# Will this change to a Trainium2 kernel pass its check?

The kernel runs 3 model parts in a row (falcon3, mt5d, qwen306) on the 8 cores of one Trainium2 chip. It is written with Tile and Bass and kept as a source tree under src/, which a build step joins into one file. The check builds it, runs it in the instruction-level simulator with the race detector on, and compares the outputs with a reference. The source before the change passes.

## The change

~~~diff
--- a/src/common/consts.py
+++ b/src/common/consts.py
@@ -49,34 +49,35 @@
     def col(self, name):
         lo, hi = self.at[name]
         return self.cols[:, lo:hi]
+    def load_vector(self, k, batch, name, n, how):
+        lo, hi = self.at[name]
+        src = k.ins[name]
+        if how == "half":
+            for h in (0, 64):
+                batch.load(self.raw, self.raw[h:h + 64, lo:hi], src.rearrange("o p -> p o"))
+        elif how == "pairs":
+            batch.load(self.raw, self.raw[:, lo:hi].rearrange("p (c m) -> p c m", m=2), src.rearrange("(c p m) -> p c m", p=128, m=2))
+        else:
+            batch.load(self.raw, self.raw[:, lo:hi], src.rearrange(how, p=128))
     def load_first(self, k):
-        load, ins = k.small.load, k.ins
-        ident = load(self.ident_f, self.ident_f[:], self.tables["ident_f"][:, :])
-        cols = []
-        for name, n, how in COLS:
-            lo, hi = self.at[name]
-            if how == "half":
-                for h in (0, 64):
-                    cols.append(load(self.raw, self.raw[h:h + 64, lo:hi], ins[name].rearrange("o p -> p o")))
-            elif how == "pairs":
-                cols.append(load(self.raw, self.raw[:, lo:hi].rearrange("p (c m) -> p c m", m=2), ins[name].rearrange("(c p m) -> p c m", p=128, m=2)))
-            else:
-                cols.append(load(self.raw, self.raw[:, lo:hi], ins[name].rearrange(how, p=128)))
-            if name == "falcon3_g_m":
-                first = list(cols)
-        k.V.wait(ident)
+        b = k.batch[0]
+        b.load(self.ident_f, self.ident_f[:], self.tables["ident_f"][:, :])
+        for name, n, how in COLS[:2]:
+            self.load_vector(k, b, name, n, how)
+        k.V.wait(b.close())
         self.ident_in = k.V.up(k.dve.tensor_copy(self.ident[:], self.ident_f[:]))
-        k.V.wait(*first)
         self.gain_in = k.V.up(k.dve.tensor_copy(self.cols[:, 0:18], self.raw[:, 0:18]))
-        self.rest = cols
     def load_rest(self, k):
-        load = k.small.load
+        b = k.batch[2]
         for n in ("causal", "turn", "pair"):
-            load(getattr(self, n), getattr(self, n)[:], self.tables[n][:, :])
-        load(self.key_at, self.key_at[:], self.tables["key_at"][:, :].to_broadcast([128, 192]))
-        load(self.core, self.core[:], self.tables["core"][ds(k.rank, 1), :, :].rearrange("c p n -> (c p) n"))
+            b.load(getattr(self, n), getattr(self, n)[:], self.tables[n][:, :])
+        b.load(self.key_at, self.key_at[:], self.tables["key_at"][:, :].to_broadcast([128, 192]))
+        b.load(self.core, self.core[:], self.tables["core"][ds(k.rank, 1), :, :].rearrange("c p n -> (c p) n"))
+        for name, n, how in COLS[2:]:
+            self.load_vector(k, b, name, n, how)
+        self.rest_in = b.close()
     def finish(self, k):
-        k.V.wait(*self.rest)
+        k.V.wait(self.rest_in)
         k.V.up(k.dve.tensor_copy(self.cols[:, 18:56], self.raw[:, 18:56]))
     def fill(self, k):
         k.pool.memset(self.ones_f[:], 1.0)
--- a/src/common/kernel.py
+++ b/src/common/kernel.py
@@ -2,7 +2,7 @@
 from concourse import mybir
 from src.common.arena import BF16, Arena
 from src.common.lines import Line
-from src.common.stream import Stream
+from src.common.stream import Batch, Stream
 ACT = mybir.ActivationFunctionType
 ALU = mybir.AluOpType
 X = mybir.AxisListType.X
@@ -17,8 +17,8 @@
         self.pe, self.act, self.dve, self.pool, self.sp = nc.tensor, nc.scalar, nc.vector, nc.gpsimd, nc.sync
         self.arena = Arena(nc)
         self.bank = self.arena.bank
-        self.w = Stream(self, self.S, "w")
-        self.small = Stream(self, self.A, "c", 4)
+        self.w = Stream(self)
+        self.batch = [Batch(self, f"c{i}") for i in range(3)]
         self.y0_all = nc.dram_tensor("y0_all", [256, 2048], BF16)
         self.y1_all = nc.dram_tensor("y1_all", [192, 768], BF16)
         self.tail_all = nc.dram_tensor("tail_all", [256, 384], BF16)
--- a/src/common/stream.py
+++ b/src/common/stream.py
@@ -1,12 +1,12 @@
 from src.common.lines import Counter
-DEPTH = 6
+DEPTH = 4
 class Stream:
-    def __init__(self, k, line, name, depth=DEPTH):
-        self.k, self.line = k, line
-        self.slots = [Counter(k, f"{name}{i}") for i in range(depth)]
+    def __init__(self, k):
+        self.k, self.line = k, k.S
+        self.slots = [Counter(k, f"w{i}") for i in range(DEPTH)]
         self.i = 0
     def load(self, tensor, dst, src):
-        slot = self.slots[self.i % len(self.slots)]
+        slot = self.slots[self.i % DEPTH]
         self.i += 1
         self.line.wait((slot, slot.n))
         mark = slot.up(self.line.eng.dma_start(out=dst, in_=src), 16)
@@ -14,4 +14,14 @@
         return mark
     def hold(self, *marks):
         self.line.wait(*marks)
+class Batch:
+    def __init__(self, k, name):
+        self.k, self.count, self.tensors = k, Counter(k, name), {}
+    def load(self, tensor, dst, src):
+        self.count.up(self.k.act.dma_start(out=dst, in_=src), 16)
+        self.tensors[id(tensor)] = tensor
+    def close(self):
+        mark = (self.count, self.count.n)
+        self.k.section.finish(mark, *self.tensors.values())
+        return mark
 
--- a/src/falcon3/attention.py
+++ b/src/falcon3/attention.py
@@ -48,5 +48,5 @@
     k.section.finish(mixed(k, 1, p.rows[1]), p.mix[1])
     k.section.uses(p.p[1], p.pT[1], p.v, k.bank[3], k.bank[5], k.c.ident)
 def send(k, t):
-    k.x.gather(k.f.mix_all[:, t], k.f.mix[t][:], "R p f -> S p R f")
+    k.x.gather(k.f.mix_all[t][:], k.f.mix[t][:], "R p f -> S p R f")
 
--- a/src/falcon3/down.py
+++ b/src/falcon3/down.py
@@ -6,7 +6,7 @@
         b = k.bank[i % 4]
         k.P.wait(p.bank_free[i % 4])
         for j in range(8):
-            k.P.wait(p.hid_in[j])
+            k.P.wait(p.hid_in[j], p.down_in[j])
             mm = k.pe.matmul(b[:, 0:256], p.down[:, j, pairs(i)], p.hid[:, j, :], start=j == 0, stop=j == 7)
         full = k.P.up(mm)
         line, copy = (k.V, k.dve.tensor_copy) if i % 2 else (k.A, k.act.copy)
--- a/src/falcon3/ffn.py
+++ b/src/falcon3/ffn.py
@@ -5,25 +5,16 @@
     p, c = k.f, k.c
     b = k.bank[7 - t]
     col = p.small[:, 12 + t:13 + t]
-    mm = k.P.up(k.pe.matmul(b[:, 256 + t:257 + t], p.ssq_all[:, t, :], c.ones_f[0:8, 0:1], start=True, stop=True))
-    ready = norms.rsqrt(k, col, b[:, 256 + t:257 + t], DIM, mm)
+    mm = k.P.up(k.pe.matmul(b[:, 256:257], p.ssq_all[:, 128 * t:128 * t + 128], c.ones_f[0:8, 0:1], start=True, stop=True))
+    ready = norms.rsqrt(k, col, b[:, 256:257], DIM, mm)
     return norms.across(k, p.rbc[:, 128 * t:128 * t + 128], col, p.diag2, b, t, ready)
-def columns(p, tokens, j):
-    c, m = j // 2, j % 2
-    if tokens < 2:
-        return p.x1_all[:, tokens, c, 128 * m:128 * m + 128]
-    return p.x1_all[:, :, c, 128 * m:128 * m + 128]
-def gate_up(k, m, tokens, lo, hi, bank):
+def gate_up(k, m, t, group):
     p = k.f
-    b = k.bank[bank]
-    at, n = (128 * tokens, 128) if tokens < 2 else (0, 256)
     for i, w in enumerate((p.gate[m // 4], p.up[m // 4])):
-        for j in (*range(lo, hi, 2), *range(lo + 1, hi, 2)):
-            out = b[:, 256 * i + at:256 * i + at + n]
-            if tokens == 2:
-                out = out.rearrange("p (t n) -> p t n", t=2)
-            mm = k.pe.matmul(out, w[:, j, 128 * (m % 4):128 * (m % 4) + 128], columns(p, tokens, j),
-                             start=i == 0 and j == 0 and tokens != 1, stop=j == 15, skip_group_check=True)
+        out = k.bank[m][:, 256 * i + 128 * t:256 * i + 128 * t + 128]
+        for j in (*range(8 * group, 8 * group + 8, 2), *range(8 * group + 1, 8 * group + 8, 2)):
+            mm = k.pe.matmul(out, w[:, j, 128 * (m % 4):128 * (m % 4) + 128], p.x1_all[t][:, j // 2, 128 * (j % 2):128 * (j % 2) + 128],
+                             start=i == 0 and j == 0 and t == 0, stop=j == 15, skip_group_check=True)
     return mm
 def unit(k, m, bank, full, rows):
     p = k.f
@@ -40,26 +31,36 @@
     k.V.wait(th_in)
     k.V.wait(k.V.up(k.dve.scalar_tensor_tensor(th[:], th[:], 1.0, g[:, 0, :], ALU.add, ALU.mult)))
     return k.V.up(k.dve.scalar_tensor_tensor(p.hid[:, m, :], th[:], 0.5, g[:, 1, :], ALU.mult, ALU.mult))
-def run(k):
+def first_group(k, h, t):
+    k.P.wait(*k.f.ffn_in.get((h, 0), ()))
+    for m in range(4 * h, 4 * h + 4):
+        mm = gate_up(k, m, t, 0)
+    return mm
+def start(k):
     p = k.f
-    for m in range(4):
-        gate_up(k, m, 0, 0, 8, m)
-    rows = [factors(k, 0)]
-    for m in range(4):
-        gate_up(k, m, 1, 0, 8, m)
-    rows.append(factors(k, 1))
-    p.hid_in, ths, p.bank_free = [], [], {}
-    for m in range(8):
-        if m < 4:
-            full = p.half_done = k.P.up(gate_up(k, m, 2, 8, 16, m))
-        else:
-            k.P.wait(*rows)
-            full = k.P.up(gate_up(k, m, 2, 0, 16, m))
-        scaled, th = unit(k, m, m, full, rows)
+    p.hid_in, p.ths, p.bank_free, p.rows = [], [], {}, []
+    for t in range(2):
+        p.started = k.P.up(first_group(k, 0, t))
+        p.rows.append(factors(k, t))
+def second_group(k, h):
+    p = k.f
+    k.P.wait(*p.ffn_in[h, 1])
+    for m in range(4 * h, 4 * h + 4):
+        gate_up(k, m, 0, 1)
+        full = k.P.up(gate_up(k, m, 1, 1))
+        scaled, th = unit(k, m, m, full, p.rows)
         p.bank_free[m] = scaled
-        ths.append(th)
+        p.ths.append(th)
         if m:
-            p.hid_in.append(close(k, m - 1, ths[m - 1]))
-    p.hid_in.append(close(k, 7, ths[7]))
-    k.section.uses(*p.gate, *p.up, p.x1_all, p.ssq_all, p.small, p.rbc, p.diag2, *p.glu, *p.th, p.hid, *k.bank, k.c.ones_f, k.c.ident_f, k.c.eps)
+            p.hid_in.append(close(k, m - 1, p.ths[m - 1]))
+    return full
+def finish(k):
+    p = k.f
+    p.half_done = second_group(k, 0)
+    k.P.wait(*p.rows)
+    for t in range(2):
+        first_group(k, 1, t)
+    second_group(k, 1)
+    p.hid_in.append(close(k, 7, p.ths[7]))
+    k.section.uses(*p.gate, *p.up, *p.x1_all, p.ssq_all, p.small, p.rbc, p.diag2, *p.glu, *p.th, p.hid, *k.bank, k.c.ones_f, k.c.ident_f, k.c.eps)
 
--- a/src/falcon3/front.py
+++ b/src/falcon3/front.py
@@ -38,7 +38,7 @@
     for t, bank in enumerate((7, 2)):
         rows = norms.across(k, p.rbc[:, 128 * t:128 * t + 128], p.small[:, t:t + 1], p.diag, k.bank[bank], t, p.factors_in)
     b = k.bank[3].bitcast(BF16)
-    k.P.wait(*p.turn_in, p.xT_in[7])
+    k.P.wait(p.first_in, p.xT_in[7])
     for i, src in enumerate((p.cos_rows, p.sin_rows)):
         for t in range(2):
             full = k.pe.transpose(b[:, 256 * i + 128 * t:256 * i + 128 * t + 128], src[:, t, :], c.ident[:])
--- a/src/falcon3/load.py
+++ b/src/falcon3/load.py
@@ -1,5 +1,4 @@
 from src.common.kernel import ds
-CONST = ("falcon3_cos", "falcon3_sin")
 def x(k):
     src = k.ins["falcon3_x"].rearrange("(t p) d -> p t d", p=128)
     p = k.f
@@ -15,27 +14,25 @@
         for h in range(2):
             for n in names:
                 p.w_in[n].append(paired(k, getattr(p, "w" + n), "falcon3_w_" + n, 4 * h, 4 * h + 4))
-def turn_rows(k):
-    p = k.f
-    p.turn_in = [k.small.load(dst, dst[:], k.ins[name].rearrange("(t p) d -> p t d", p=128))
-                 for dst, name in ((p.cos_rows, "falcon3_cos"), (p.sin_rows, "falcon3_sin"))]
-def own_columns(k):
-    p = k.f
+def first(k):
+    p, b = k.f, k.batch[1]
+    for dst, name in ((p.cos_rows, "falcon3_cos"), (p.sin_rows, "falcon3_sin")):
+        b.load(dst, dst[:], k.ins[name].rearrange("(t p) d -> p t d", p=128))
     own = k.ins["falcon3_x"][:, ds(k.rank * 256, 256)]
-    p.own_in = k.small.load(p.x_own, p.x_own[:], own.rearrange("(t p) d -> p t d", p=128))
+    b.load(p.x_own, p.x_own[:], own.rearrange("(t p) d -> p t d", p=128))
+    p.first_in = b.close()
 def wo(k):
-    paired(k, k.f.wo, "falcon3_w_o", 0, 8)
-def gate_up(k, h, groups=1):
-    p = k.f
-    n = 8 // groups
-    for g in range(groups):
-        for tensor, name in ((p.gate[h], "falcon3_w_gate"), (p.up[h], "falcon3_w_up")):
-            src = k.ins[name].rearrange("(c p m) n -> p c m n", p=128, m=2)
-            dst = tensor[:].rearrange("p (c m) n -> p c m n", m=2)
-            for m in range(2):
-                k.w.load(tensor, dst[:, n * g:n * g + n, m, :], src[:, n * g:n * g + n, m, 512 * h:512 * h + 512])
+    for h in range(2):
+        paired(k, k.f.wo, "falcon3_w_o", 4 * h, 4 * h + 4)
+def gate_up(k, h, group):
+    p, c = k.f, slice(4 * group, 4 * group + 4)
+    marks = p.ffn_in[h, group] = []
+    for tensor, name in ((p.gate[h], "falcon3_w_gate"), (p.up[h], "falcon3_w_up")):
+        src = k.ins[name].rearrange("(c p m) n -> p c m n", p=128, m=2)
+        dst = tensor[:].rearrange("p (c m) n -> p c m n", m=2)
+        for m in range(2):
+            marks.append(k.w.load(tensor, dst[:, c, m, :], src[:, c, m, 512 * h:512 * h + 512]))
 def down(k):
     src = k.ins["falcon3_w_down"].rearrange("(k p) n -> p k n", p=128)
-    for lo, hi in ((0, 768), (768, 1408), (1408, 2048)):
-        k.w.load(k.f.down, k.f.down[:, :, lo:hi], src[:, :, lo:hi])
+    k.f.down_in = [k.w.load(k.f.down, k.f.down[:, j, :], src[:, j, :]) for j in range(8)]
 
--- a/src/falcon3/plan.py
+++ b/src/falcon3/plan.py
@@ -3,6 +3,7 @@
 EARLY = (F_FRONT, F_FRONT)
 class Plan:
     def __init__(self, a):
+        self.ffn_in = {}
         A = a.region("A")
         self.x_rows = A.take("f_x_rows", [128, 2, 2048], BF16, EARLY)
         self.xT = A.take("f_xT", [128, 16, 256], BF16, EARLY)
@@ -15,10 +16,10 @@
             self.up.append(B.take(f"f_up{h}", [128, 16, 512], BF16, (F_FRONT, last)))
         self.down = a.region("C").take("f_down", [128, 8, 2048], BF16, (F_FRONT, M_QKV))
         E = a.region("E")
-        self.mix_all = E.take("f_mix_all", [128, 2, 8, 256], BF16, (F_ATT, F_WO2))
-        self.x1_all = E.take("f_x1_all", [128, 2, 8, 256], BF16, (F_WO, F_FFN2))
+        self.mix_all = [E.take(f"f_mix_all{t}", [128, 8, 256], BF16, (F_ATT, F_WO2)) for t in range(2)]
+        self.x1_all = [E.take(f"f_x1_all{t}", [128, 8, 256], BF16, (F_WO, F_FFN2)) for t in range(2)]
         self.x1_own = E.take("f_x1_own", [128, 8, 64], BF16, (F_WO2, M_SELF))
-        self.ssq_all = E.take("f_ssq_all", [8, 2, 128], F32, (F_WO, F_FFN))
+        self.ssq_all = E.take("f_ssq_all", [8, 256], F32, (F_WO, F_FFN))
         self.part_in = a.region("E", 0).take("f_part_in", [128, 8, 512], BF16, (F_DOWN, M_SELF))
         self.part = a.region("E", 8).take("f_part", [128, 8, 512], BF16, (F_DOWN, M_QKV))
         self.junk = a.region("E", 8).take("f_junk", [128, 2048], BF16, EARLY)
@@ -39,7 +40,7 @@
         self.x1g = [W.take(f"f_x1g{t}", [128, 256], BF16, (F_WO, F_FFN)) for t in range(2)]
         self.sq = [W.take(f"f_sq{t}", [128, 256], BF16, (F_WO, F_WO2)) for t in range(2)]
         self.x1b = W.take("f_x1b", [128, 8, 64], BF16, (F_WO, F_FFN))
-        self.ssq = [W.take(f"f_ssq{t}", [1, 128], F32, (F_WO, F_FFN)) for t in range(2)]
+        self.ssq = W.take("f_ssq", [1, 256], F32, (F_WO, F_FFN))
         self.diag2 = W.take("f_diag2", [128, 2, 128], F32, (F_WO, F_FFN))
         T = a.region("S", 16, 5)
         self.s = [T.take(f"f_s{t}", [128, 256], F32, (F_ATT, F_ATT)) for t in range(2)]
--- a/src/falcon3/wo.py
+++ b/src/falcon3/wo.py
@@ -5,7 +5,7 @@
 def own_x(k):
     p = k.f
     b = k.bank[6].bitcast(BF16)
-    k.P.wait(p.v_in, p.own_in)
+    k.P.wait(p.v_in, p.first_in)
     for m in range(2):
         for t in range(2):
             full = k.pe.transpose(b[:, 256 * m + 128 * t:256 * m + 128 * t + 128], p.x_own[:, t, pairs(m)], k.c.ident[:])
@@ -17,26 +17,29 @@
     b = k.bank[t]
     for m in range(2):
         for j in range(16):
-            mm = k.pe.matmul(b[:, 128 * m:128 * m + 128], p.wo[:, j, pairs(m)], p.mix_all[:, t, j // 2, 128 * (j % 2):128 * (j % 2) + 128],
+            mm = k.pe.matmul(b[:, 128 * m:128 * m + 128], p.wo[:, j, pairs(m)], p.mix_all[t][:, j // 2, 128 * (j % 2):128 * (j % 2) + 128],
                              start=j == 0 and m == 0, stop=j == 15, skip_group_check=True)
     half = slice(128 * t, 128 * t + 128)
     k.V.wait(k.P.up(mm))
-    x1 = k.V.up(k.dve.tensor_tensor(p.x1f[t][:], b[:, 0:256].rearrange("p (m n) -> p m n", m=2), p.x_ownT[:, :, half], ALU.add))
-    p.x1_in = x1
-    k.A.wait(x1)
-    sq = k.A.up(k.act.activation(p.sq[t][:], p.x1f[t][:].rearrange("p m n -> p (m n)"), ACT.Square))
+    p.x1_in = k.V.up(k.dve.tensor_tensor(p.x1f[t][:], b[:, 0:256].rearrange("p (m n) -> p m n", m=2), p.x_ownT[:, :, half], ALU.add))
     gain = c.col("falcon3_g_m").unsqueeze(2).to_broadcast([128, 2, 128])
-    k.V.wait(x1)
+    k.V.wait(p.x1_in)
     gained = k.V.up(k.dve.tensor_tensor(p.x1g[t][:].rearrange("p (m n) -> p m n", m=2), p.x1f[t][:], gain, ALU.mult))
-    k.P.wait(sq)
-    for m in range(2):
-        mm = k.pe.matmul(k.bank[2 + t][0:1, 0:128], c.ones[:, 0:1], p.sq[t][:, 128 * m:128 * m + 128], start=m == 0, stop=m == 1)
+    k.A.wait(p.x1_in)
+    p.sq_in = k.A.up(k.act.activation(p.sq[t][:], p.x1f[t][:].rearrange("p m n -> p (m n)"), ACT.Square))
+    k.section.finish(gained, p.x1g[t])
+    k.section.uses(p.wo, p.mix_all[t], p.x1f[t], p.sq[t], p.x_ownT, b, c.cols)
+def squares(k):
+    p = k.f
+    b = k.bank[2]
+    k.P.wait(p.sq_in)
+    for t in range(2):
+        for m in range(2):
+            mm = k.pe.matmul(b[0:1, 128 * t:128 * t + 128], k.c.ones[:, 0:1], p.sq[t][:, 128 * m:128 * m + 128],
+                             start=t == 0 and m == 0, stop=m == 1, skip_group_check=True)
     k.A.wait(k.P.up(mm))
-    ssq = k.A.up(k.act.copy(p.ssq[t][:], k.bank[2 + t][0:1, 0:128]))
-    s = k.section
-    s.finish(gained, p.x1g[t])
-    s.finish(ssq, p.ssq[t])
-    s.uses(p.wo, p.mix_all, p.x1f[t], p.sq[t], p.x_ownT, k.bank[t], k.bank[2 + t], c.cols, c.ones)
+    k.section.finish(k.A.up(k.act.copy(p.ssq[:], b[0:1, 0:256])), p.ssq)
+    k.section.uses(*p.sq, b, k.c.ones)
 def residual(k):
     p = k.f
     dst = p.x1b[:].rearrange("p s (m n) -> p m s n", m=2)
@@ -48,9 +51,9 @@
     k.section.finish(k.G.up(last), p.x1b)
     k.section.uses(*p.x1f)
 def send(k, t):
-    p = k.f
-    k.x.gather(p.x1_all[:, t], p.x1g[t][:], "R p f -> S p R f")
-    k.x.gather(p.ssq_all[:, t], p.ssq[t][:], "R p f -> S (R p) f")
+    k.x.gather(k.f.x1_all[t][:], k.f.x1g[t][:], "R p f -> S p R f")
+def send_squares(k):
+    k.x.gather(k.f.ssq_all[:], k.f.ssq[:], "R p f -> S (R p) f")
 def send_residual(k):
     k.x.scatter(k.f.x1_own[:], k.f.x1b[:], "R p S f -> S p R f")
 
--- a/src/mt5d/load.py
+++ b/src/mt5d/load.py
@@ -4,20 +4,25 @@
     k.w.load(p.mem, p.mem[0:32, 1, :], ins["mt5d_mem"][128:160, :])
     plain(k, p.wck, "w_ck")
     plain(k, p.wcv, "w_cv")
-def plain(k, dst, name):
-    k.w.load(dst, dst[:], k.ins["mt5d_" + name].rearrange("(k p) n -> p k n", p=128))
-def paired(k, dst, name):
+def plain(k, dst, name, pieces=1):
+    src = k.ins["mt5d_" + name].rearrange("(k p) n -> p k n", p=128)
+    n = dst.shape[1] // pieces
+    for i in range(pieces):
+        k.w.load(dst, dst[:, n * i:n * i + n], src[:, n * i:n * i + n])
+def paired(k, dst, name, pieces=1):
     src = k.ins["mt5d_" + name].rearrange("(c p m) n -> p c (m n)", p=128, m=2)
-    k.w.load(dst, dst[:].rearrange("p (c m) n -> p c (m n)", m=2), src)
+    n = 3 // pieces
+    for i in range(pieces):
+        k.w.load(dst, dst[:].rearrange("p (c m) n -> p c (m n)", m=2)[:, n * i:n * i + n], src[:, n * i:n * i + n])
 def first(k):
     for n in ("q", "k", "v"):
-        paired(k, getattr(k.m, "w" + n), "w_" + n)
+        paired(k, getattr(k.m, "w" + n), "w_" + n, 3)
 def second(k):
-    plain(k, k.m.wo, "w_o")
-    paired(k, k.m.wcq, "w_cq")
+    plain(k, k.m.wo, "w_o", 3)
+    paired(k, k.m.wcq, "w_cq", 3)
 def third(k):
     p = k.m
-    plain(k, p.wco, "w_co")
+    plain(k, p.wco, "w_co", 3)
     paired(k, p.gate, "w_gate")
     paired(k, p.up, "w_up")
     plain(k, p.down, "w_down")
--- a/src/qwen306/load.py
+++ b/src/qwen306/load.py
@@ -3,7 +3,7 @@
     k.w.load(dst, dst[:].rearrange("p (c m) n -> p c (m n)", m=2), src)
 def past(k, dst, name):
     src = k.ins[name].rearrange("b o (t p) d -> p (b o t) d", p=128)
-    return [k.w.load(dst, dst[:, 4 * h:4 * h + 4].rearrange("p b t d -> p (b t) d"), src[:, 16 * h:16 * h + 16, :]) for h in range(4)]
+    return [k.w.load(dst, dst[:, 2 * h:2 * h + 2].rearrange("p b t d -> p (b t) d"), src[:, 8 * h:8 * h + 8, :]) for h in range(8)]
 def keys(k):
     past(k, k.q.k_rows, "qwen306_k_past")
 def front(k):
--- a/src/schedule.py
+++ b/src/schedule.py
@@ -9,41 +9,46 @@
 def falcon3(k):
     with Section(k):
         k.c.fill(k)
-        k.rank = k.act.partition_id()
         load.x(k)
         k.c.load_first(k)
-        load.turn_rows(k)
-        load.own_columns(k)
+        k.rank = k.act.partition_id()
+        load.first(k)
         k.c.load_rest(k)
         load.qkv(k)
         load.wo(k)
-        load.gate_up(k, 0, 2)
-        load.gate_up(k, 1)
-        load.down(k)
+        load.gate_up(k, 0, 0)
         front.run(k)
+        k.c.finish(k)
         attention.first(k)
         wo.own_x(k)
-        k.c.finish(k)
         k.section.uses(*k.c.all, k.c.raw)
     attention.send(k, 0)
     with Section(k):
         attention.second(k)
-        m_load.first(k)
-        m_load.memory(k)
     attention.send(k, 1)
     for t in range(2):
         with Section(k):
             wo.run(k, t)
-            if t:
-                wo.residual(k)
         wo.send(k, t)
+    with Section(k):
+        wo.squares(k)
+        wo.residual(k)
+    wo.send_squares(k)
     wo.send_residual(k)
     with Section(k):
-        ffn.run(k)
+        ffn.start(k)
+        k.w.hold(k.f.started)
+        load.gate_up(k, 0, 1)
+        load.gate_up(k, 1, 0)
+        load.gate_up(k, 1, 1)
+        load.down(k)
+        ffn.finish(k)
         down.product(k, range(6))
+        m_load.first(k)
         m_load.second(k)
         k.w.hold(k.f.half_done)
         m_load.third(k)
+        m_load.memory(k)
     down.send(k, 0, 6)
 def mt5d(k):
     p = k.m
@@ -132,7 +137,7 @@
     m.norm = Columns(k, 6, 32, 768, m.sq, m.hg, m.r)
     q.norm = Columns(k, 8, 16, 1024, q.sq, q.hg, q.r)
     k.turner = cache.Turner(k)
-    into = (f.mix_all, f.x1_all, f.ssq_all, f.x1_own, f.part_in, m.k_all, *m.v_all, m.ck_all, m.cv_all, m.h_all, m.part_in, m.next_in, q.sum1, q.sum2)
+    into = (*f.mix_all, *f.x1_all, f.ssq_all, f.x1_own, f.part_in, m.k_all, *m.v_all, m.ck_all, m.cv_all, m.h_all, m.part_in, m.next_in, q.sum1, q.sum2)
     k.x = Exchange(k, 22, [t[:] for t in into] + [t[:, :] for t in (k.y0_all, k.y1_all, k.tail_all)])
     with tc.manual_schedule():
         falcon3(k)
~~~

## Review

No result has been printed yet; the change reworks constant loading, the falcon3 load order, the exchange tiles and the FFN order. What do Line, Counter and Section in src/common/lines.py do: which counter does each increment reach, and what does finish or uses record?

~~~text
$ cat -n src/common/lines.py | sed -n '1,42p'
1	class Counter:
2	    def __init__(self, k, name):
3	        self.sem, self.n, self.base = k.tc.alloc_semaphore(name), 0, 0
4	        k.counters.append(self)
5	    def up(self, ins, by=1):
6	        ins.then_inc(self.sem, by)
7	        self.n += by
8	        return self, self.n
9	class Line(Counter):
10	    def __init__(self, k, eng, name):
11	        super().__init__(k, name)
12	        self.eng, self.seen = eng, {}
13	    def wait(self, *marks):
14	        for m in marks:
15	            if m is None:
16	                continue
17	            who, n = m
18	            if n > who.base and n > self.seen.get(who, 0):
19	                self.eng.wait_ge(who.sem, n - who.base)
20	                self.seen[who] = n
21	class Section:
22	    def __init__(self, k):
23	        self.k, self.done, self.rest = k, {}, {}
24	    def __enter__(self):
25	        for c in self.k.counters:
26	            c.base = c.n
27	        self.body = self.k.tc.tile_critical(done=self.done)
28	        self.body.__enter__()
29	        self.k.section = self
30	        return self
31	    def finish(self, mark, *tensors):
32	        who, n = mark
33	        self.done.setdefault((who.sem, n - who.base), []).extend(t[:] for t in tensors)
34	    def uses(self, *tensors):
35	        self.rest.update({id(t): t for t in tensors})
36	    def __exit__(self, *exc):
37	        if exc[0] is None:
38	            for c in self.k.counters:
39	                if c.n > c.base:
40	                    self.finish((c, c.n), *(self.rest.values() if isinstance(c, Line) else ()))
41	        self.k.section = None
42	        return self.body.__exit__(*exc)
~~~

Lines 13 to 19 show a wait dropped when its count is at or below the section's base. In which order do the sections, loads and exchanges of falcon3 and mt5d run in src/schedule.py before the change?

~~~text
$ cat -n src/schedule.py | sed -n '1,80p'
1	from src.common.consts import Consts
2	from src.common.exchange import Exchange
3	from src.common.kernel import Kernel
4	from src.common.lines import Section
5	from src.common.norms import Columns
6	from src.falcon3 import attention, down, ffn, front, load, plan, reduce, wo
7	from src.mt5d import attention as m_attention, cross, ffn as m_ffn, load as m_load, memory, out, plan as m_plan, qkv, reduce as m_reduce
8	from src.qwen306 import attention as q_attention, cache, ffn as q_ffn, load as q_load, plan as q_plan, qkv as q_qkv
9	def falcon3(k):
10	    with Section(k):
11	        k.c.fill(k)
12	        k.rank = k.act.partition_id()
13	        load.x(k)
14	        k.c.load_first(k)
15	        load.turn_rows(k)
16	        load.own_columns(k)
17	        k.c.load_rest(k)
18	        load.qkv(k)
19	        load.wo(k)
20	        load.gate_up(k, 0, 2)
21	        load.gate_up(k, 1)
22	        load.down(k)
23	        front.run(k)
24	        attention.first(k)
25	        wo.own_x(k)
26	        k.c.finish(k)
27	        k.section.uses(*k.c.all, k.c.raw)
28	    attention.send(k, 0)
29	    with Section(k):
30	        attention.second(k)
31	        m_load.first(k)
32	        m_load.memory(k)
33	    attention.send(k, 1)
34	    for t in range(2):
35	        with Section(k):
36	            wo.run(k, t)
37	            if t:
38	                wo.residual(k)
39	        wo.send(k, t)
40	    wo.send_residual(k)
41	    with Section(k):
42	        ffn.run(k)
43	        down.product(k, range(6))
44	        m_load.second(k)
45	        k.w.hold(k.f.half_done)
46	        m_load.third(k)
47	    down.send(k, 0, 6)
48	def mt5d(k):
49	    p = k.m
50	    with Section(k):
51	        q_load.keys(k)
52	        down.product(k, range(6, 11))
53	        memory.turn(k)
54	        qkv.begin(k, reduce.add_up(k, 0, 6, 4, k.V))
55	        qkv.mask(k)
56	        down.product(k, (11, 12))
57	        h = p.norm.end(k.bank[5], p.h[:])
58	        k.section.uses(p.h)
59	        free = qkv.keys_values(k, h)
60	    qkv.send(k)
61	    with Section(k):
62	        qkv.query(k, p.wq, h, 4)
63	        down.product(k, (13, 14, 15))
64	    down.send(k, 6, 16, block=True)
65	    with Section(k):
66	        memory.project(k, free)
67	        q_load.values(k)
68	        q_load.front(k)
69	    memory.send(k)
70	    memory.tail(k)
71	    with Section(k):
72	        b = reduce.add_up(k, 6, 16, 4, k.A)
73	        reduce.rows(k, (0, 1), (b,))
74	    reduce.send(k)
75	    reduce.store(k)
76	    with Section(k):
77	        m_attention.run(k)
78	        out.add_to_x(k, p.wo, 7)
79	        p.norm.begin(p.x[:], "mt5d_g_c", p.x_in)
80	        h = p.norm.end(k.bank[0], p.h[:])
~~~

schedule.py showed gate_up, down and m_load.first changing sections. What are the lifetimes and regions of the falcon3 tiles in plan.py, above all gate, up, down, ssq, ssq_all and the mix_all and x1_all tiles?

~~~text
$ cat -n src/falcon3/plan.py | sed -n '1,53p'
1	from src.common.arena import BF16, F32
2	from src.common.stages import F_ATT, F_DOWN, F_DOWN2, F_FFN, F_FFN2, F_FRONT, F_WO, F_WO2, M_QKV, M_SELF
3	EARLY = (F_FRONT, F_FRONT)
4	class Plan:
5	    def __init__(self, a):
6	        A = a.region("A")
7	        self.x_rows = A.take("f_x_rows", [128, 2, 2048], BF16, EARLY)
8	        self.xT = A.take("f_xT", [128, 16, 256], BF16, EARLY)
9	        self.wq, self.wk, self.wv = (A.take(f"f_w{n}", [128, 16, 256], BF16, EARLY) for n in "qkv")
10	        self.wo = A.take("f_wo", [128, 16, 256], BF16, (F_FRONT, F_WO2))
11	        self.gate, self.up = [], []
12	        for h, last in ((0, F_FFN), (1, F_FFN2)):
13	            B = a.region(f"B{h}")
14	            self.gate.append(B.take(f"f_gate{h}", [128, 16, 512], BF16, (F_FRONT, last)))
15	            self.up.append(B.take(f"f_up{h}", [128, 16, 512], BF16, (F_FRONT, last)))
16	        self.down = a.region("C").take("f_down", [128, 8, 2048], BF16, (F_FRONT, M_QKV))
17	        E = a.region("E")
18	        self.mix_all = E.take("f_mix_all", [128, 2, 8, 256], BF16, (F_ATT, F_WO2))
19	        self.x1_all = E.take("f_x1_all", [128, 2, 8, 256], BF16, (F_WO, F_FFN2))
20	        self.x1_own = E.take("f_x1_own", [128, 8, 64], BF16, (F_WO2, M_SELF))
21	        self.ssq_all = E.take("f_ssq_all", [8, 2, 128], F32, (F_WO, F_FFN))
22	        self.part_in = a.region("E", 0).take("f_part_in", [128, 8, 512], BF16, (F_DOWN, M_SELF))
23	        self.part = a.region("E", 8).take("f_part", [128, 8, 512], BF16, (F_DOWN, M_QKV))
24	        self.junk = a.region("E", 8).take("f_junk", [128, 2048], BF16, EARLY)
25	        S = a.region("S", 0, 8)
26	        self.q, self.k, self.v = (S.take(f"f_{n}", [128, 2, 256], BF16, (F_FRONT, F_ATT)) for n in "qkv")
27	        self.mix = [S.take(f"f_mix{t}", [128, 256], BF16, (F_ATT, F_WO2)) for t in range(2)]
28	        self.x_own = S.take("f_x_own", [128, 2, 256], BF16, (F_FRONT, F_WO2))
29	        self.x_ownT = S.take("f_x_ownT", [128, 2, 256], BF16, (F_FRONT, F_WO2))
30	        self.rbc = S.take("f_rbc", [128, 256], F32, (F_FRONT, F_FFN2))
31	        self.small = S.take("f_small", [128, 16], F32, (F_FRONT, F_FFN))
32	        F = a.region("S", 8, 8)
33	        self.t1, self.t2 = (F.take(f"f_t{i}", [128, 2, 256], F32, EARLY) for i in (1, 2))
34	        self.cos, self.sin = (F.take(f"f_{n}", [128, 256], F32, EARLY) for n in ("cos", "sin"))
35	        self.cos_rows, self.sin_rows = (F.take(f"f_{n}_rows", [128, 2, 128], BF16, EARLY) for n in ("cos", "sin"))
36	        self.diag = F.take("f_diag", [128, 2, 128], F32, EARLY)
37	        W = a.region("S", 8, 8)
38	        self.x1f = [W.take(f"f_x1f{t}", [128, 2, 128], F32, (F_WO, F_FFN)) for t in range(2)]
39	        self.x1g = [W.take(f"f_x1g{t}", [128, 256], BF16, (F_WO, F_FFN)) for t in range(2)]
40	        self.sq = [W.take(f"f_sq{t}", [128, 256], BF16, (F_WO, F_WO2)) for t in range(2)]
41	        self.x1b = W.take("f_x1b", [128, 8, 64], BF16, (F_WO, F_FFN))
42	        self.ssq = [W.take(f"f_ssq{t}", [1, 128], F32, (F_WO, F_FFN)) for t in range(2)]
43	        self.diag2 = W.take("f_diag2", [128, 2, 128], F32, (F_WO, F_FFN))
44	        T = a.region("S", 16, 5)
45	        self.s = [T.take(f"f_s{t}", [128, 256], F32, (F_ATT, F_ATT)) for t in range(2)]
46	        self.p = [T.take(f"f_p{t}", [128, 256], BF16, (F_ATT, F_ATT)) for t in range(2)]
47	        self.pT = [T.take(f"f_pT{t}", [128, 2, 128], BF16, (F_ATT, F_ATT)) for t in range(2)]
48	        self.hid = a.region("S", 0).take("f_hid", [128, 8, 256], BF16, (F_FFN, M_QKV))
49	        self.th = [a.region("S", 4 + t).take(f"f_th{t}", [128, 256], F32, (F_FFN, F_FFN2)) for t in range(2)]
50	        self.glu = [a.region("S", 16 + 2 * t).take(f"f_glu{t}", [128, 2, 256], F32, (F_FFN, F_FFN2)) for t in range(2)]
51	        Y = a.region("S", 8, 5)
52	        self.y0T = Y.take("f_y0T", [128, 16, 32], BF16, (F_DOWN, M_SELF))
53	        self.y0r = Y.take("f_y0r", [32, 2048], BF16, (F_DOWN, M_SELF))
~~~

The plan shows the split tiles keep their bytes: two of 4096 in place of one of 8192, and ssq 1024 in place of two of 512. What does stream.py hold: the old Stream with its depth and slot counters?

~~~text
$ grep -rnE '^.*[^ ].*$' src/common/stream.py
1:from src.common.lines import Counter
2:DEPTH = 6
3:class Stream:
4:    def __init__(self, k, line, name, depth=DEPTH):
5:        self.k, self.line = k, line
6:        self.slots = [Counter(k, f"{name}{i}") for i in range(depth)]
7:        self.i = 0
8:    def load(self, tensor, dst, src):
9:        slot = self.slots[self.i % len(self.slots)]
10:        self.i += 1
11:        self.line.wait((slot, slot.n))
12:        mark = slot.up(self.line.eng.dma_start(out=dst, in_=src), 16)
13:        self.k.section.finish(mark, tensor)
14:        return mark
15:    def hold(self, *marks):
16:        self.line.wait(*marks)
~~~

Which region and lifetime does mt5d give its weights wq, wk, wv, wo, wcq, wco, gate, up, down and its memory tiles, given that some of them now load at other points?

~~~text
$ cat -n src/mt5d/plan.py | sed -n '1,58p'
1	from src.common.arena import BF16, F32
2	from src.common.stages import F_DOWN2, F_FFN, F_FFN2, F_FRONT, M_CO, M_CROSS, M_FFN, M_MID, M_OUT, M_QKV, M_SELF, Q_ATT, Q_QKV
3	class Plan:
4	    def __init__(self, a):
5	        D = a.region("D")
6	        self.mem = D.take("m_mem", [128, 2, 768], BF16, (F_FRONT, F_DOWN2))
7	        self.memT = D.take("m_memT", [128, 6, 160], BF16, (F_FRONT, M_QKV))
8	        self.wck = D.take("m_wck", [128, 6, 384], BF16, (F_FRONT, M_QKV))
9	        self.wcv = D.take("m_wcv", [128, 6, 384], BF16, (F_FRONT, M_QKV))
10	        D = a.region("D")
11	        self.ck = D.take("m_ck", [128, 3, 160], BF16, (M_QKV, M_SELF))
12	        self.cv = D.take("m_cv", [128, 384], BF16, (M_QKV, M_SELF))
13	        self.cv2 = D.take("m_cv2", [32, 384], BF16, (M_QKV, M_SELF))
14	        C = a.region("C")
15	        self.ck_all = C.take("m_ck_all", [128, 8, 480], BF16, (M_SELF, M_CROSS))
16	        self.cv_all = C.take("m_cv_all", [128, 8, 384], BF16, (M_SELF, M_CROSS))
17	        self.cv_tail = C.take("m_cv_tail", [128, 768], BF16, (M_SELF, M_CROSS))
18	        A = a.region("A")
19	        for n, last in (("wq", M_QKV), ("wk", M_QKV), ("wv", M_QKV), ("wo", M_MID), ("wcq", M_MID)):
20	            setattr(self, n, A.take("m_" + n, [128, 6, 768], BF16, (F_FFN, last)))
21	        B = a.region("B0")
22	        self.wco = B.take("m_wco", [128, 6, 768], BF16, (F_FFN2, M_CO))
23	        self.gate = B.take("m_gate", [128, 6, 256], BF16, (F_FFN2, M_FFN))
24	        self.up = B.take("m_up", [128, 6, 256], BF16, (F_FFN2, M_FFN))
25	        self.down = B.take("m_down", [128, 2, 768], BF16, (F_FFN2, M_FFN))
26	        self.k_all = B.take("m_k_all", [128, 8, 144], BF16, (M_QKV, M_SELF))
27	        self.v_all = [B.take(f"m_v_all{u}", [96, 768], BF16, (M_QKV, M_SELF)) for u in range(2)]
28	        self.h_all = B.take("m_h_all", [128, 8, 144], BF16, (M_CO, M_FFN))
29	        self.part_in = B.take("m_part_in", [128, 8, 144], BF16, (M_FFN, Q_ATT))
30	        self.next_in = B.take("m_next_in", [128, 8, 96], BF16, (M_FFN, Q_QKV))
31	        S = a.region("S", 4, 4)
32	        live = (F_DOWN2, Q_ATT)
33	        self.x = S.take("m_x", [128, 6, 32], F32, live)
34	        self.h = S.take("m_h", [128, 6, 32], BF16, live)
35	        self.hg = S.take("m_hg", [128, 6, 32], F32, live)
36	        self.sq = S.take("m_sq", [128, 6, 32], BF16, live)
37	        self.r = S.take("m_r", [128, 32], F32, live)
38	        self.q = S.take("m_q", [128, 6, 32], BF16, live)
39	        self.mix = S.take("m_mix", [128, 6, 32], BF16, live)
40	        self.mask = S.take("m_mask", [128, 192], F32, live)
41	        self.small = S.take("m_small", [128, 16], F32, live)
42	        S = a.region("S", 13, 8)
43	        self.k = S.take("m_k", [128, 6, 24], BF16, (M_QKV, M_SELF))
44	        self.v = S.take("m_v", [32, 768], BF16, (M_QKV, M_SELF))
45	        self.s = [S.take(f"m_s{i}", [128, 192], F32, (M_SELF, M_SELF)) for i in range(3)]
46	        self.p = [S.take(f"m_p{i}", [128, 192], BF16, (M_SELF, M_SELF)) for i in range(3)]
47	        self.pT = [S.take(f"m_pT{i}", [96, 2, 128], BF16, (M_SELF, M_SELF)) for i in range(3)]
48	        S = a.region("S", 13, 8)
49	        self.cp = [S.take(f"m_cp{i}", [128, 640], BF16, (M_CROSS, M_CROSS)) for i in range(3)]
50	        self.cpT = [S.take(f"m_cpT{i}", [128, 5, 128], BF16, (M_CROSS, M_CROSS)) for i in range(3)]
51	        E = a.region("E", 8, 8)
52	        self.hn = E.take("m_hn", [128, 6, 24], BF16, (M_CO, M_FFN))
53	        self.hid = E.take("m_hid", [128, 2, 192], BF16, (M_FFN, M_FFN))
54	        self.g = [E.take(f"m_g{i}", [128, 192], F32, (M_FFN, M_FFN)) for i in range(2)]
55	        self.part = E.take("m_part", [128, 8, 6, 24], BF16, (M_FFN, Q_ATT))
56	        self.next = E.take("m_next", [128, 6, 16], BF16, (M_FFN, Q_ATT))
57	        self.y1T = E.take("m_y1T", [128, 6, 24], BF16, (M_OUT, Q_ATT))
58	        self.y1r = E.take("m_y1r", [24, 768], BF16, (M_OUT, Q_ATT))
~~~

Mt5d's A tiles end at 46080 of region A's bytes and wco, gate, up, down lie from byte 0 of B0, behind half_done. What do the constants load and copy: COLS order, the widths of the first two columns, and where raw and cols lie?

~~~text
$ cat -n src/common/consts.py | sed -n '1,80p'
1	import numpy as np
2	from src.common.arena import BF16, F32
3	from src.common.kernel import ds
4	from src.common.stages import END, F_FRONT
5	NEG = -1.0e30
6	LIFE = (F_FRONT, END)
7	COLS = (
8	    ("falcon3_g_a", 16, "pairs"), ("falcon3_g_m", 2, "(p k) -> p k"),
9	    ("mt5d_g_a", 6, "pairs"), ("mt5d_g_c", 6, "pairs"), ("mt5d_g_m", 6, "pairs"),
10	    ("qwen306_g_a", 8, "pairs"), ("qwen306_g_m", 8, "pairs"),
11	    ("qwen306_g_qn", 1, "(p k) -> p k"), ("qwen306_g_kn", 1, "(p k) -> p k"), ("qwen306_cos", 1, "half"), ("qwen306_sin", 1, "half"),
12	)
13	def per_core_table():
14	    t = np.zeros((8, 128, 2), np.float32)
15	    for c in range(8):
16	        t[c, :, 0] = 24 * c + np.arange(128) % 32
17	        t[c, :, 1] = float(c == 0)
18	    return t
19	def half_turn():
20	    m = np.zeros((128, 128), np.float32)
21	    m[np.arange(64) + 64, np.arange(64)] = -1.0
22	    m[np.arange(64), np.arange(64) + 64] = 1.0
23	    return m
24	class Consts:
25	    def __init__(self, k):
26	        region, nc = k.arena.region("K"), k.nc
27	        take = lambda name, shape, dtype: region.take("c_" + name, shape, dtype, LIFE)
28	        self.ident_f, self.ident = take("ident_f", [128, 128], F32), take("ident", [128, 128], BF16)
29	        self.ones_f, self.ones = take("ones_f", [128, 128], F32), take("ones", [128, 128], BF16)
30	        self.causal = take("causal", [128, 256], F32)
31	        self.turn = take("turn", [128, 128], F32)
32	        self.pair = take("pair", [32, 16], F32)
33	        self.core = take("core", [128, 2], F32)
34	        self.key_at = take("key_at", [128, 192], F32)
35	        self.eps = take("eps", [128, 1], F32)
36	        self.raw = take("cols_raw", [128, 64], BF16)
37	        self.cols = take("cols", [128, 64], F32)
38	        self.at, at = {}, 0
39	        for name, n, _ in COLS:
40	            self.at[name] = (at, at + n)
41	            at += n
42	        tables = {
43	            "ident_f": np.eye(128), "causal": np.concatenate([np.zeros((128, 128)), np.triu(np.full((128, 128), NEG), 1)], 1),
44	            "turn": half_turn(), "pair": np.where(np.arange(32)[:, None] // 2 == np.arange(16)[None], 0.0, NEG),
45	            "core": per_core_table(), "key_at": np.arange(192)[None],
46	        }
47	        self.tables = {n: nc.inline_tensor(t.astype(np.float32), "t_" + n) for n, t in tables.items()}
48	        self.all = (self.ident_f, self.ident, self.ones_f, self.ones, self.causal, self.turn, self.pair, self.core, self.key_at, self.eps, self.cols)
49	    def col(self, name):
50	        lo, hi = self.at[name]
51	        return self.cols[:, lo:hi]
52	    def load_first(self, k):
53	        load, ins = k.small.load, k.ins
54	        ident = load(self.ident_f, self.ident_f[:], self.tables["ident_f"][:, :])
55	        cols = []
56	        for name, n, how in COLS:
57	            lo, hi = self.at[name]
58	            if how == "half":
59	                for h in (0, 64):
60	                    cols.append(load(self.raw, self.raw[h:h + 64, lo:hi], ins[name].rearrange("o p -> p o")))
61	            elif how == "pairs":
62	                cols.append(load(self.raw, self.raw[:, lo:hi].rearrange("p (c m) -> p c m", m=2), ins[name].rearrange("(c p m) -> p c m", p=128, m=2)))
63	            else:
64	                cols.append(load(self.raw, self.raw[:, lo:hi], ins[name].rearrange(how, p=128)))
65	            if name == "falcon3_g_m":
66	                first = list(cols)
67	        k.V.wait(ident)
68	        self.ident_in = k.V.up(k.dve.tensor_copy(self.ident[:], self.ident_f[:]))
69	        k.V.wait(*first)
70	        self.gain_in = k.V.up(k.dve.tensor_copy(self.cols[:, 0:18], self.raw[:, 0:18]))
71	        self.rest = cols
72	    def load_rest(self, k):
73	        load = k.small.load
74	        for n in ("causal", "turn", "pair"):
75	            load(getattr(self, n), getattr(self, n)[:], self.tables[n][:, :])
76	        load(self.key_at, self.key_at[:], self.tables["key_at"][:, :].to_broadcast([128, 192]))
77	        load(self.core, self.core[:], self.tables["core"][ds(k.rank, 1), :, :].rearrange("c p n -> (c p) n"))
78	    def finish(self, k):
79	        k.V.wait(*self.rest)
80	        k.V.up(k.dve.tensor_copy(self.cols[:, 18:56], self.raw[:, 18:56]))
~~~

consts.py shows load_rest kept no marks; batch 2 sums 16 DMAs. The hazards are causal, the 256 in one count, and the start in bank 7. On which engine does attention.first read the causal mask, and what has that engine waited for by then?

~~~text
$ cat -n src/falcon3/attention.py | sed -n '1,51p'
1	from src.common.arena import BF16
2	from src.common.kernel import ACT, ALU, X
3	from src.falcon3.config import SCALE
4	def scores(k, t):
5	    p, c = k.f, k.c
6	    n = 128 * (t + 1)
7	    b = k.bank[t]
8	    k.P.wait(p.q_in, p.k_in)
9	    for d in range(2):
10	        mm = k.pe.matmul(b[:, 0:n], p.q[:, d, 128 * t:128 * t + 128], p.k[:, d, 0:n], start=d == 0, stop=d == 1)
11	    m = p.small[:, 4 + 4 * t:5 + 4 * t]
12	    k.V.wait(k.P.up(mm))
13	    k.V.wait(k.V.up(k.dve.tensor_tensor(p.s[t][:, 0:n], b[:, 0:n], c.causal[:, 256 - n:256], ALU.add)))
14	    k.V.wait(k.V.up(k.dve.reduce_max(m, p.s[t][:, 0:n], X)))
15	    k.A.wait(k.V.up(k.dve.tensor_scalar(m, m, -SCALE, None, ALU.mult)))
16	    r = p.small[:, 5 + 4 * t:6 + 4 * t]
17	    return k.A.up(k.act.activation(p.p[t][:, 0:n], p.s[t][:, 0:n], ACT.Exp, bias=m, scale=SCALE, accum_out=r))
18	def weigh(k, t, exps):
19	    p = k.f
20	    n = 128 * (t + 1)
21	    r = p.small[:, 5 + 4 * t:6 + 4 * t]
22	    k.V.wait(exps)
23	    k.V.wait(k.V.up(k.dve.reciprocal(r, r)))
24	    return k.V.up(k.dve.tensor_scalar(p.p[t][:, 0:n], p.p[t][:, 0:n], r, None, ALU.mult))
25	def mixed(k, t, rows):
26	    p, c = k.f, k.c
27	    b = k.bank[2 + t].bitcast(BF16)
28	    k.P.wait(rows)
29	    for j in range(t + 1):
30	        full = k.pe.transpose(b[:, 128 * j:128 * j + 128], p.p[t][:, 128 * j:128 * j + 128], c.ident[:])
31	    k.V.wait(k.P.up(full))
32	    turned = k.V.up(k.dve.tensor_copy(p.pT[t][:, 0:t + 1, :], b[:, 0:128 * (t + 1)].rearrange("p (j n) -> p j n", n=128)))
33	    k.P.wait(turned, p.v_in)
34	    o = k.bank[4 + t]
35	    for d in range(2):
36	        for j in range(t + 1):
37	            mm = k.pe.matmul(o[:, 128 * d:128 * d + 128], p.v[:, j, d::2], p.pT[t][:, j, :], start=j == 0, stop=j == t)
38	    k.A.wait(k.P.up(mm))
39	    return k.A.up(k.act.copy(p.mix[t][:], o[:, 0:256]))
40	def first(k):
41	    p = k.f
42	    p.exps = [scores(k, t) for t in range(2)]
43	    p.rows = [weigh(k, t, p.exps[t]) for t in range(2)]
44	    k.section.finish(mixed(k, 0, p.rows[0]), p.mix[0])
45	    k.section.uses(*p.s, *p.p, p.pT[0])
46	def second(k):
47	    p = k.f
48	    k.section.finish(mixed(k, 1, p.rows[1]), p.mix[1])
49	    k.section.uses(p.p[1], p.pT[1], p.v, k.bank[3], k.bank[5], k.c.ident)
50	def send(k, t):
51	    k.x.gather(k.f.mix_all[:, t], k.f.mix[t][:], "R p f -> S p R f")
~~~

Attention reads causal on V, where the moved finish would wait first; that race is closed if finish covers it. Which columns of the bank do norms.rsqrt and norms.across read and write, given that factors now puts its sum in column 256 for both t?

~~~text
$ cat -n src/common/norms.py | sed -n '1,36p'
1	from src.common.kernel import ACT, ALU
2	def rsqrt(k, out, total, dim, after):
3	    k.A.wait(after)
4	    k.A.wait(k.A.up(k.act.activation(out, total, ACT.Ln, bias=k.c.eps[0:out.shape[0], :], scale=1.0 / dim)))
5	    return k.A.up(k.act.activation(out, out, ACT.Exp, scale=-0.5))
6	def across(k, out, col, diag, bank, t, after):
7	    c = k.c
8	    k.V.wait(after)
9	    d = k.V.up(k.dve.tensor_scalar(diag[:, t, :], c.ident_f[:], col, None, ALU.mult))
10	    k.P.wait(d)
11	    mm = k.P.up(k.pe.matmul(bank[:, 0:128], c.ones_f[:], diag[:, t, :], start=True, stop=True))
12	    k.A.wait(mm)
13	    return k.A.up(k.act.copy(out, bank[:, 0:128]))
14	class Columns:
15	    def __init__(self, k, tiles, tokens, dim, sq, gained, factor):
16	        self.k, self.tiles, self.tokens, self.dim = k, tiles, tokens, dim
17	        self.sq, self.gained, self.factor, self.read = sq, gained, factor, None
18	    def begin(self, x, gain, after):
19	        k = self.k
20	        k.A.wait(after, self.read)
21	        self.squares = k.A.up(k.act.activation(self.sq[:], x, ACT.Square))
22	        k.V.wait(after)
23	        wide = k.c.col(gain).unsqueeze(2).to_broadcast([128, self.tiles, self.tokens])
24	        self.ready = k.V.up(k.dve.tensor_tensor(self.gained[:], x, wide, ALU.mult))
25	    def end(self, bank, out):
26	        k, n = self.k, self.tokens
27	        k.P.wait(self.squares)
28	        for i in range(self.tiles):
29	            mm = k.pe.matmul(bank[:, 0:n], k.c.ones[:], self.sq[:, i, :], start=i == 0, stop=i == self.tiles - 1)
30	        self.read = k.P.up(mm)
31	        factor = rsqrt(k, self.factor[:], bank[:, 0:n], self.dim, self.read)
32	        m = out.shape[2]
33	        k.V.wait(factor, self.ready)
34	        k.section.uses(self.sq, self.gained, self.factor, bank, k.c.cols, k.c.ones, k.c.eps)
35	        wide = self.factor[:, 0:m].unsqueeze(1).to_broadcast([128, self.tiles, m])
36	        return k.V.up(k.dve.tensor_tensor(out, self.gained[:, :, 0:m], wide, ALU.mult))
~~~

src/common/norms.py lines 11 and 13 keep columns 0 to 127 apart from 256. What do the old ffn lines 28 to 64 wait for in unit and close?

~~~text
$ cat -n src/falcon3/ffn.py | sed -n '1,64p'
1	from src.common import norms
2	from src.common.kernel import ACT, ALU
3	from src.falcon3.config import DIM
4	def factors(k, t):
5	    p, c = k.f, k.c
6	    b = k.bank[7 - t]
7	    col = p.small[:, 12 + t:13 + t]
8	    mm = k.P.up(k.pe.matmul(b[:, 256 + t:257 + t], p.ssq_all[:, t, :], c.ones_f[0:8, 0:1], start=True, stop=True))
9	    ready = norms.rsqrt(k, col, b[:, 256 + t:257 + t], DIM, mm)
10	    return norms.across(k, p.rbc[:, 128 * t:128 * t + 128], col, p.diag2, b, t, ready)
11	def columns(p, tokens, j):
12	    c, m = j // 2, j % 2
13	    if tokens < 2:
14	        return p.x1_all[:, tokens, c, 128 * m:128 * m + 128]
15	    return p.x1_all[:, :, c, 128 * m:128 * m + 128]
16	def gate_up(k, m, tokens, lo, hi, bank):
17	    p = k.f
18	    b = k.bank[bank]
19	    at, n = (128 * tokens, 128) if tokens < 2 else (0, 256)
20	    for i, w in enumerate((p.gate[m // 4], p.up[m // 4])):
21	        for j in (*range(lo, hi, 2), *range(lo + 1, hi, 2)):
22	            out = b[:, 256 * i + at:256 * i + at + n]
23	            if tokens == 2:
24	                out = out.rearrange("p (t n) -> p t n", t=2)
25	            mm = k.pe.matmul(out, w[:, j, 128 * (m % 4):128 * (m % 4) + 128], columns(p, tokens, j),
26	                             start=i == 0 and j == 0 and tokens != 1, stop=j == 15, skip_group_check=True)
27	    return mm
28	def unit(k, m, bank, full, rows):
29	    p = k.f
30	    g, th = p.glu[m % 2], p.th[m % 2]
31	    last = p.hid_in[m - 2] if m >= 2 else None
32	    k.V.wait(full, *rows, last)
33	    scaled = k.V.up(k.dve.tensor_tensor(g[:], k.bank[bank][:].rearrange("p (i n) -> p i n", i=2),
34	                                        p.rbc[:].unsqueeze(1).to_broadcast([128, 2, 256]), ALU.mult))
35	    k.A.wait(scaled, last)
36	    return scaled, k.A.up(k.act.activation(th[:], g[:, 0, :], ACT.Tanh, scale=0.5))
37	def close(k, m, th_in):
38	    p = k.f
39	    g, th = p.glu[m % 2], p.th[m % 2]
40	    k.V.wait(th_in)
41	    k.V.wait(k.V.up(k.dve.scalar_tensor_tensor(th[:], th[:], 1.0, g[:, 0, :], ALU.add, ALU.mult)))
42	    return k.V.up(k.dve.scalar_tensor_tensor(p.hid[:, m, :], th[:], 0.5, g[:, 1, :], ALU.mult, ALU.mult))
43	def run(k):
44	    p = k.f
45	    for m in range(4):
46	        gate_up(k, m, 0, 0, 8, m)
47	    rows = [factors(k, 0)]
48	    for m in range(4):
49	        gate_up(k, m, 1, 0, 8, m)
50	    rows.append(factors(k, 1))
51	    p.hid_in, ths, p.bank_free = [], [], {}
52	    for m in range(8):
53	        if m < 4:
54	            full = p.half_done = k.P.up(gate_up(k, m, 2, 8, 16, m))
55	        else:
56	            k.P.wait(*rows)
57	            full = k.P.up(gate_up(k, m, 2, 0, 16, m))
58	        scaled, th = unit(k, m, m, full, rows)
59	        p.bank_free[m] = scaled
60	        ths.append(th)
61	        if m:
62	            p.hid_in.append(close(k, m - 1, ths[m - 1]))
63	    p.hid_in.append(close(k, 7, ths[7]))
64	    k.section.uses(*p.gate, *p.up, p.x1_all, p.ssq_all, p.small, p.rbc, p.diag2, *p.glu, *p.th, p.hid, *k.bank, k.c.ones_f, k.c.ident_f, k.c.eps)
~~~

Of the hazards, causal is closed for V. Which tiles and banks does the end of front.run declare to section 1, and at which point are q_in, k_in and v_in set?

~~~text
$ cat -n src/falcon3/front.py | sed -n '77,94p'
77	def run(k):
78	    p = k.f
79	    transpose_x(k)
80	    token_factors(k)
81	    project(k, "q", 4, 0)
82	    project(k, "k", 5, 0)
83	    turn_tables(k)
84	    q = project(k, "q", 4, 1)
85	    kk = project(k, "k", 5, 1)
86	    p.q_in = turn(k, 4, p.q, q)
87	    p.k_in = turn(k, 5, p.k, kk)
88	    project_v(k, 0)
89	    k.A.wait(project_v(k, 1))
90	    for t in range(2):
91	        v = k.act.activation(p.v[:, t, :], k.bank[6][:, 256 * t:256 * t + 256], ACT.Copy, scale=p.small[:, t:t + 1])
92	    p.v_in = k.A.up(v)
93	    k.section.uses(p.x_rows, p.xT, p.wq, p.wk, p.wv, p.junk, p.small, p.rbc, p.diag, p.cos, p.sin, p.cos_rows, p.sin_rows,
94	                   p.t1, p.t2, p.q, p.k, p.v, *k.bank)
~~~

front.run declares all banks to section 1 at line 94. What do the pieces of paired and the old gate_up in falcon3/load.py write?

~~~text
$ cat -n src/falcon3/load.py | sed -n '1,40p'
1	from src.common.kernel import ds
2	CONST = ("falcon3_cos", "falcon3_sin")
3	def x(k):
4	    src = k.ins["falcon3_x"].rearrange("(t p) d -> p t d", p=128)
5	    p = k.f
6	    p.x_in = [[k.w.load(p.x_rows, p.x_rows[:, t, 1024 * h:1024 * h + 1024], src[:, t, 1024 * h:1024 * h + 1024]) for t in range(2)] for h in range(2)]
7	def paired(k, tensor, name, lo, hi):
8	    src = k.ins[name].rearrange("(c p m) n -> p c (m n)", p=128, m=2)
9	    dst = tensor[:].rearrange("p (c m) n -> p c (m n)", m=2)
10	    return k.w.load(tensor, dst[:, lo:hi], src[:, lo:hi])
11	def qkv(k):
12	    p = k.f
13	    p.w_in = {"q": [], "k": [], "v": []}
14	    for names in ("qk", "v"):
15	        for h in range(2):
16	            for n in names:
17	                p.w_in[n].append(paired(k, getattr(p, "w" + n), "falcon3_w_" + n, 4 * h, 4 * h + 4))
18	def turn_rows(k):
19	    p = k.f
20	    p.turn_in = [k.small.load(dst, dst[:], k.ins[name].rearrange("(t p) d -> p t d", p=128))
21	                 for dst, name in ((p.cos_rows, "falcon3_cos"), (p.sin_rows, "falcon3_sin"))]
22	def own_columns(k):
23	    p = k.f
24	    own = k.ins["falcon3_x"][:, ds(k.rank * 256, 256)]
25	    p.own_in = k.small.load(p.x_own, p.x_own[:], own.rearrange("(t p) d -> p t d", p=128))
26	def wo(k):
27	    paired(k, k.f.wo, "falcon3_w_o", 0, 8)
28	def gate_up(k, h, groups=1):
29	    p = k.f
30	    n = 8 // groups
31	    for g in range(groups):
32	        for tensor, name in ((p.gate[h], "falcon3_w_gate"), (p.up[h], "falcon3_w_up")):
33	            src = k.ins[name].rearrange("(c p m) n -> p c m n", p=128, m=2)
34	            dst = tensor[:].rearrange("p (c m) n -> p c m n", m=2)
35	            for m in range(2):
36	                k.w.load(tensor, dst[:, n * g:n * g + n, m, :], src[:, n * g:n * g + n, m, 512 * h:512 * h + 512])
37	def down(k):
38	    src = k.ins["falcon3_w_down"].rearrange("(k p) n -> p k n", p=128)
39	    for lo, hi in ((0, 768), (768, 1408), (1408, 2048)):
40	        k.w.load(k.f.down, k.f.down[:, :, lo:hi], src[:, :, lo:hi])
~~~

The last lines show paired and gate_up before the change; by the diff the new splits cover the same bytes. The 16 unthrottled DMAs stay only likely safe. Does the changed kernel pass its check?

## Verdict

1. The change batches the constant loads, splits mix_all and x1_all, sends ssq once, and moves the gate and up loads other than group (0, 0), the down loads and mt5d's first and memory loads into the FFN section.
2. Batches: each puts all its DMAs on one counter; V and P wait on the closing mark, the full count. Causal was read on V (attention.py 13) with no mark kept by load_rest; finish now makes V wait first.
3. Memory: mix_all and x1_all keep 8192 bytes (2 x 4096), ssq 1024 (2 x 512); the lifetimes stay.
4. Gate and up: group 0 writes j 0 to 7, group 1 j 8 to 15. P waits on ffn_in in the section; Tile orders group (0, 0) through finish(mark, tensor).
5. mt5d third overwrites B0 behind half_done, P's mark after m = 3, the last use of gate[0] and up[0]. First and second write region A, whose readers lie in earlier, listed sections.
6. Deadlock weighs most: S waits for started, then loads what second_group needs; half_done needs group (0, 1), already ahead on S. No cycle.
7. Banks: squares opens bank 2 once; section 1 lists all banks. P waits for rows before banks 6 and 7 are reused; across uses columns 0 to 127, the sum column 256.
8. Open: 16 DMAs (count 256) queue unthrottled; the lines read show no refusal, so this is likely harmless.

Forecast: passes.

## The check

~~~text
tile_stack_falcon3_mt5d_qwen306.py: 40 modules, 1525 lines
Relative error of output 0 in the simulator: 4.504e-03
Relative error of output 1 in the simulator: 7.213e-03
Relative error of output 2 in the simulator: 7.249e-03
1 passed
~~~

## What the pass rests on

The changed kernel passed, with 4.504e-03 as the first output's relative error. One wait to test is P's wait for ffn_in[h, 1], behind loads of the same section. Where do lib's files name the race check and the uninitialized read?

~~~text
$ grep -rnE 'RaceCondition|uninitialized|potentially conflicting' lib/concourse
(library or docs, not printed)
~~~

How do lines 25 to 66 of the changed ffn.py stand in src/ now, and does the wait on ffn_in in second_group occur once?

~~~text
$ cat -n src/falcon3/ffn.py | sed -n '10,66p'
10	    return norms.across(k, p.rbc[:, 128 * t:128 * t + 128], col, p.diag2, b, t, ready)
11	def gate_up(k, m, t, group):
12	    p = k.f
13	    for i, w in enumerate((p.gate[m // 4], p.up[m // 4])):
14	        out = k.bank[m][:, 256 * i + 128 * t:256 * i + 128 * t + 128]
15	        for j in (*range(8 * group, 8 * group + 8, 2), *range(8 * group + 1, 8 * group + 8, 2)):
16	            mm = k.pe.matmul(out, w[:, j, 128 * (m % 4):128 * (m % 4) + 128], p.x1_all[t][:, j // 2, 128 * (j % 2):128 * (j % 2) + 128],
17	                             start=i == 0 and j == 0 and t == 0, stop=j == 15, skip_group_check=True)
18	    return mm
19	def unit(k, m, bank, full, rows):
20	    p = k.f
21	    g, th = p.glu[m % 2], p.th[m % 2]
22	    last = p.hid_in[m - 2] if m >= 2 else None
23	    k.V.wait(full, *rows, last)
24	    scaled = k.V.up(k.dve.tensor_tensor(g[:], k.bank[bank][:].rearrange("p (i n) -> p i n", i=2),
25	                                        p.rbc[:].unsqueeze(1).to_broadcast([128, 2, 256]), ALU.mult))
26	    k.A.wait(scaled, last)
27	    return scaled, k.A.up(k.act.activation(th[:], g[:, 0, :], ACT.Tanh, scale=0.5))
28	def close(k, m, th_in):
29	    p = k.f
30	    g, th = p.glu[m % 2], p.th[m % 2]
31	    k.V.wait(th_in)
32	    k.V.wait(k.V.up(k.dve.scalar_tensor_tensor(th[:], th[:], 1.0, g[:, 0, :], ALU.add, ALU.mult)))
33	    return k.V.up(k.dve.scalar_tensor_tensor(p.hid[:, m, :], th[:], 0.5, g[:, 1, :], ALU.mult, ALU.mult))
34	def first_group(k, h, t):
35	    k.P.wait(*k.f.ffn_in.get((h, 0), ()))
36	    for m in range(4 * h, 4 * h + 4):
37	        mm = gate_up(k, m, t, 0)
38	    return mm
39	def start(k):
40	    p = k.f
41	    p.hid_in, p.ths, p.bank_free, p.rows = [], [], {}, []
42	    for t in range(2):
43	        p.started = k.P.up(first_group(k, 0, t))
44	        p.rows.append(factors(k, t))
45	def second_group(k, h):
46	    p = k.f
47	    k.P.wait(*p.ffn_in[h, 1])
48	    for m in range(4 * h, 4 * h + 4):
49	        gate_up(k, m, 0, 1)
50	        full = k.P.up(gate_up(k, m, 1, 1))
51	        scaled, th = unit(k, m, m, full, p.rows)
52	        p.bank_free[m] = scaled
53	        p.ths.append(th)
54	        if m:
55	            p.hid_in.append(close(k, m - 1, p.ths[m - 1]))
56	    return full
57	def finish(k):
58	    p = k.f
59	    p.half_done = second_group(k, 0)
60	    k.P.wait(*p.rows)
61	    for t in range(2):
62	        first_group(k, 1, t)
63	    second_group(k, 1)
64	    p.hid_in.append(close(k, 7, p.ths[7]))
65	    k.section.uses(*p.gate, *p.up, *p.x1_all, p.ssq_all, p.small, p.rbc, p.diag2, *p.glu, *p.th, p.hid, *k.bank, k.c.ones_f, k.c.ident_f, k.c.eps)
~~~

ffn.py line 47 holds the wait, once; lib/concourse/race_detector.pyi lines 41 and 141 name the race and lib/concourse/bass_interp_rust.pyi 453 the uninitialized check. When does the race detector treat a DMA's write as complete for a later reader?

~~~text
$ cat -n lib/concourse/race_detector.pyi | sed -n '95,160p'
(library or docs, not printed)
~~~

In which order does the interpreter run the race check and the uninitialized check of one instruction, as far as its stub tells?

~~~text
$ grep -rnE 'uninitialized|race.?detect|before the (read|check)|DMA.*(applied|copied|at issue|at completion)' lib/concourse/bass_interp_rust.pyi
(library or docs, not printed)
~~~

The order of race and uninitialized checks was not shown and stays open. Does the changed kernel still pass once P's wait for ffn_in[h, 1] in second_group is gone?

The wait at line 47 of src/falcon3/ffn.py holds P until the group 1 halves of gate and up, loaded in this same section behind k.w.hold(k.f.started), have landed. Tile adds no waits between instructions of one section, and first_group waits for group 0 alone. Without it, P's matmuls read j 8 to 15 of f_gate0 while the DMAs that S starts after p.started still write them, with nothing between S's transfers and P's reads. The kernel should fail with a data race on f_gate0.

~~~diff
--- a/src/falcon3/ffn.py
+++ b/src/falcon3/ffn.py
@@ -44,7 +44,6 @@
         p.rows.append(factors(k, t))
 def second_group(k, h):
     p = k.f
-    k.P.wait(*p.ffn_in[h, 1])
     for m in range(4 * h, 4 * h + 4):
         gate_up(k, m, 0, 1)
         full = k.P.up(gate_up(k, m, 1, 1))
~~~

The build should pass; the run likely stops with RaceCondition between a PE matmul that reads f_gate0 in second_group and an SP DMA that writes its group 1 half; an uninitialized read is the less likely message.

~~~text
tile_stack_falcon3_mt5d_qwen306.py: 40 modules, 1524 lines
E   concourse.bass_interp.WorkerRaceCondition: Worker process crashed during simulation: 1 (exit code 1), 2 (exit code 1), 3 (exit code 1), 4 (exit code 1), 5 (exit code 1), 6 (exit code 1), 7 (exit code 1), 8 (exit code 1)
E   Worker 1 raised bass_rust.RaceCondition: Single-core race (core 0)
E   READ(timed_kernel/f_gate0_112) without proper synchronization with prior op WRITE(timed_kernel/f_gate0_112) that updates w0 to 80, but this READ only waited on w0 >= 64. The prior op is SDMA packets on HWDGE queue of SP (qSPDynamicHW) engines 0,1,2,3,4,5,6,7,8,9,10,11,12,13,14,15 (#16 on engine 0).
E   Prior Instruction I-903 :  SP DMACopy wait:S[w0]>=64 out=[dt.bfloat16@timed_kernel/f_gate0_112_set+4096:[[8192, 128], [1024, 4], [1, 512]]] in=[dt.bfloat16@falcon3_w_gate_set+1048576:[[2048, 128], [262144, 4], [1, 512]]] queue=qSPDynamicHW mode=Copy oob_is_err=True cce_op=AluOpType.bypass single_packet=False ant_dge_precooked=True  update:S[w0]+=16 layer=timed_kernel
E   Current Instruction I-939 :  PE Matmult out=[dt.float32@bank0_set:[[512, 128], [1, 128]]] in=[dt.bfloat16@timed_kernel/f_x1_all0_119_set+1024:[[2048, 128], [1, 128]], dt.bfloat16@timed_kernel/f_gate0_112_set+4096:[[8192, 128], [1, 128]]] start_tensor_calc=False stop_tensor_calc=False tile_size=(128, 128) tile_position=(0, 0)  layer=timed_kernel
E   Prior WRITE AP: PhysicalAccessPattern(ap=[[8192, 128], [1024, 4], [1, 512]], offset=4096, dtype=dt.bfloat16, dynamic_ap_info=None, memref='timed_kernel/f_gate0_112', memsetref='timed_kernel/f_gate0_112_set', shape_register=None, bass_ap=None)
E   Current READ AP: PhysicalAccessPattern(ap=[[8192, 128], [1, 128]], offset=4096, dtype=dt.bfloat16, dynamic_ap_info=None, memref='timed_kernel/f_gate0_112', memsetref='timed_kernel/f_gate0_112_set', shape_register=None, bass_ap=None)
E   Shadow view of prior WRITE:592
E   Shadow view of current READ:596
E   Prior Instruction Traceback:
E     File "test_sim_stack_falcon3_mt5d_qwen306.py", line 1161, in test_tile_stack_falcon3_mt5d_qwen306
E       _rtest()
E     File "test_sim_stack_falcon3_mt5d_qwen306.py", line 867, in test_tile_stack_falcon3_mt5d_qwen306
E       _ret = tile_stack_falcon3_mt5d_qwen306_kernel(tc, ins, outs)
E     File "src/main.py:6, in tile_stack_falcon3_mt5d_qwen306_kernel
E       schedule__run(tc, ins, outs)
E     File "src/schedule.py:143, in schedule__run
E       schedule__falcon3(k)
E     File "src/schedule.py:41, in schedule__falcon3
E       falcon3_load__gate_up(k, 0, 1)
E     File "src/falcon3/load.py:34, in falcon3_load__gate_up
E       marks.append(k.w.load(tensor, dst[:, c, m, :], src[:, c, m, 512 * h:512 * h + 512]))
E     File "src/common/stream.py:12, in load
E       mark = slot.up(self.line.eng.dma_start(out=dst, in_=src), 16)
E   Current Instruction Traceback:
E     File "test_sim_stack_falcon3_mt5d_qwen306.py", line 1161, in test_tile_stack_falcon3_mt5d_qwen306
E       _rtest()
E     File "test_sim_stack_falcon3_mt5d_qwen306.py", line 867, in test_tile_stack_falcon3_mt5d_qwen306
E       _ret = tile_stack_falcon3_mt5d_qwen306_kernel(tc, ins, outs)
E     File "src/main.py:6, in tile_stack_falcon3_mt5d_qwen306_kernel
E       schedule__run(tc, ins, outs)
E     File "src/schedule.py:143, in schedule__run
E       schedule__falcon3(k)
E     File "src/schedule.py:45, in schedule__falcon3
E       falcon3_ffn__finish(k)
E     File "src/falcon3/ffn.py:58, in falcon3_ffn__finish
E       p.half_done = falcon3_ffn__second_group(k, 0)
E     File "src/falcon3/ffn.py:48, in falcon3_ffn__second_group
E       falcon3_ffn__gate_up(k, m, 0, 1)
E     File "src/falcon3/ffn.py:16, in falcon3_ffn__gate_up
E       mm = k.pe.matmul(out, w[:, j, 128 * (m % 4):128 * (m % 4) + 128], p.x1_all[t][:, j // 2, 128 * (j % 2):128 * (j % 2) + 128],
E   caused by RuntimeError: in instruction I-939: OpDebugInfo(OpDebugInfoData { op_name: None, tensorizer_id: None, filename: Some("tile_stack_falcon3_mt5d_qwen306.py"), lineno: Some(393), bass_funcname: Some("falcon3_ffn__gate_up"), kernel_name: Some("test_tile_stack_falcon3_mt5d_qwen306:timed_kernel"), 
E   (The other workers' errors are in this exception's `raised`, and on stderr.)
1 failed
~~~

## Why

The changed kernel passed. On SP, its FFN section loads the group 1 half of f_gate0 after p.started, and second_group in src/falcon3/ffn.py makes PE wait for the ffn_in[h, 1] marks before reading it. With that wait removed, worker 1 raised RaceCondition: PE's matmul read f_gate0 at offset 4096 having waited only for w0 >= 64, while SP's DMA there raises w0 to 80. The edit removed the wait for both h and the error shows h = 0, so h = 1 is not isolated, nor are the constant batches or the half_done hold. PE's reads of x_own (own_in before the change, first_in after) and of f_gate0's group 1 (ffn_in) held behind the marks of loads in their own section; f_gate0's group 1 raced without that wait.

Read before the verdict: src/common/lines.py:1-42, src/schedule.py:1-80, src/falcon3/plan.py:1-53, src/mt5d/plan.py:1-58, src/common/consts.py:1-80, src/falcon3/attention.py:1-51, src/common/norms.py:1-36, src/falcon3/ffn.py:1-64, src/falcon3/front.py:77-94, src/falcon3/load.py:1-40.
